# Will this change to a Trainium2 kernel pass its check?

The kernel runs 4 model parts in a row (lintf, samvit, mingru, tinystar) on the 8 cores of one Trainium2 chip. It is written with Tile and Bass and kept as a source tree under src/, which a build step joins into one file. The check builds it, runs it in the instruction-level simulator with the race detector on, and compares the outputs with a reference. The source before the change passes.

## The change

~~~diff
--- a/src/common/env.py
+++ b/src/common/env.py
@@ -12,6 +12,7 @@
     stream: Any = None
     shared: Any = None
     vectors_used: int = 0
+    split: Any = None
     y0: Any = None
     y1: Any = None
     y2: Any = None
--- a/src/common/exchange.py
+++ b/src/common/exchange.py
@@ -23,6 +23,13 @@
         inc = self.cc.remote_dma_broadcast_einops(dst, src, remote_sem=sem, repeat=pattern)
         self.cc.wait_inc(sem, inc, acquire=[dst])
         return self.cc.last_trigger
+    def gather_from(self, senders, dst_of, src, dst):
+        sem, last = self.slots.pop(0), None
+        for arm in self.env.tc.SwitchCoreId([POOL], n=ARMS):
+            me = rank_of(arm)
+            for r in range(CORES) if me in senders else ():
+                self.cc.remote_dma(dst_of(me), src, remote_sem=sem, **route(arm, (me + r) % CORES))
+            self.cc.wait_inc(sem, sum(engines_to(arm, me, r) for r in senders), acquire=[dst])
     def scatter_all(self, dst, src, pattern):
         sem = self.slots.pop(0)
         inc = self.cc.remote_dma_broadcast_einops(dst, src, remote_sem=sem, rearrange=pattern)
--- a/src/common/mm.py
+++ b/src/common/mm.py
@@ -1,3 +1,4 @@
+from src.common.types import ALU
 def contract(env, out, steps, opened=False, last=True):
     done = []
     for i, (lhs, rhs) in enumerate(steps):
@@ -9,6 +10,15 @@
     env.nc.tensor.matmul(
         out, lhsT=env.const.ident[0:n, 0:n], rhs=x, start=False, stop=late, skip_group_check=late
     )
+def split_rows(env, tenant, tag, ps, first, width):
+    nc, (rows, n) = env.nc, ps.shape
+    key = tenant.name + tag
+    if first == 0:
+        env.split[key] = [tenant.tile(f"{tag}_{part}", [rows, width]) for part in ("hi", "lo")]
+    hi, lo = (tile[:, first : first + n] for tile in env.split[key])
+    nc.scalar.copy(out=hi, in_=ps)
+    nc.vector.tensor_tensor(out=lo, in0=ps, in1=hi, op=ALU.subtract)
+    return env.split[key]
 def columns_of(env, ps, weight, moving, first=0, halves=1):
     blocks, kt = ps.shape[1], weight.shape[1]
     for i in range(blocks):
--- a/src/lintf/mlp.py
+++ b/src/lintf/mlp.py
@@ -1,34 +1,36 @@
-from src.common.mm import columns_of, contract
+from src.common.mm import add_rows, columns_of, contract, split_rows
 from src.common.norms import layer_norm
 from src.common.turn import normed_columns
-from src.common.types import ACT, ALU, F32, P
+from src.common.types import ACT, P
 from src.lintf import config as c
 def open_banks(env, plan):
     plan.ps_up = [env.arena.bank(bank, [P, c.CHUNK, c.ROWS]) for bank in c.BANKS["up"]]
     plan.ps_y = env.arena.bank(c.BANKS["y"], [c.ROWS, c.D])
-    plan.vec.open_rows(plan.ps_y[:], "b_mdown")
     for j, ps in enumerate(plan.ps_up):
         plan.vec.open_columns(ps[:], "b_mup", j * c.CHUNK)
+    plan.vec.open_rows(plan.ps_y[:], "b_mdown")
 def normed(env, plan):
     xn = layer_norm(env, plan.t, "m", [(0, plan.ps_o[:])], c.EPS, c.D)
-    plan.x1 = plan.t.tile("x1", [c.ROWS, c.D], F32)
-    open_banks(env, plan)
     plan.hm = plan.t.tile("hm", [P, c.KT, c.ROWS])
     normed_columns(
         env, c.BANKS["turn_m"], xn, lambda k: plan.hm[:, k, :], plan.vec, "g_m", "b_m", c.KT, runs=True
     )
-    env.nc.scalar.copy(out=plan.x1[:], in_=plan.ps_o[:])
+    open_banks(env, plan)
+    plan.x1 = split_rows(env, plan.t, "x1", plan.ps_o[:], 0, c.D)
 def mlp(env, plan):
     nc = env.nc
     hid = plan.t.tile("hid", [P, c.HT, c.ROWS])
     def down(j):
         steps = [(hid[:, j * c.CHUNK + i, :], plan.down[j][:, i, :]) for i in range(c.CHUNK)]
         contract(env, plan.ps_y[:], steps, opened=True, last=j == len(plan.down) - 1)
+    for part in plan.x1:
+        add_rows(env, plan.ps_y[:], part[:])
     for j, ps in enumerate(plan.ps_up):
         columns_of(env, ps, plan.up, lambda k: plan.hm[:, k, :], first=j * c.CHUNK)
         nc.scalar.activation(out=hid[:, j * c.CHUNK : (j + 1) * c.CHUNK, :], in_=ps[:], func=ACT.Gelu_apprx_tanh)
         if j:
             down(j - 1)
     down(len(plan.ps_up) - 1)
-    nc.vector.tensor_tensor(out=env.y0[:], in0=plan.ps_y[:], in1=plan.x1[:], op=ALU.add)
+def round_out(env, plan):
+    env.nc.scalar.copy(out=env.y0[:], in_=plan.ps_y[:])
 
--- a/src/lintf/qkv.py
+++ b/src/lintf/qkv.py
@@ -24,10 +24,10 @@
     contract(env, plan.ps_v[:], [(plan.h[:, k, :], w["w_v"][:, k, :]) for k in range(c.KT)], opened=True)
     plan.k = t.tile("k", [c.ROWS, c.D])
     plan.low, plan.exp = t.tile("low", [P, c.D]), t.tile("exp", [P, c.D])
+    env.nc.scalar.copy(out=plan.v[:, :, 0 : c.E], in_=plan.ps_v[:].rearrange("p (h e) -> p h e", e=c.E))
     for a in (0, c.D // 2):
         half = slice(a, a + c.D // 2)
         elu_plus_one(env, plan.k[:, half], plan.ps_k[:, half], plan.low[:, half], plan.exp[:, half])
-    env.nc.scalar.copy(out=plan.v[:, :, 0 : c.E], in_=plan.ps_v[:].rearrange("p (h e) -> p h e", e=c.E))
 def queries(env, plan):
     columns_of(env, plan.ps_q, plan.weights["w_q"], lambda k: plan.h[:, k, :])
     plan.q = plan.t.tile("q", [P, c.KT, c.ROWS])
--- a/src/mingru/gates.py
+++ b/src/mingru/gates.py
@@ -4,15 +4,18 @@
 from src.common.turn import normed_columns
 from src.common.types import ACT, ALU, F32, P
 from src.mingru import config as c
-def share_rows(env, plan):
-    xn = rms_norm(env, plan.t, "a", env.y1[:, 0 : c.D], c.EPS)
+def share_rows(env, plan, x):
+    xn = rms_norm(env, plan.t, "a", x, c.EPS)
     own = plan.t.tile("h_own", [P, c.KT, c.BLOCK])
     normed_columns(env, c.BANKS["turn_a"], xn, lambda k: own[:, k, :], plan.vec, "g_a", None, c.KT, runs=True)
     plan.h = env.shared["mg_h"]
-    sent = env.ex.gather_all(plan.h[:], own[:].rearrange("p k t -> p (k t)"), "R p f -> S p R f")
+    sent = env.ex.gather_from(
+        range(c.BLOCKS), lambda r: plan.h[:, r, :], own[:].rearrange("p k t -> p (k t)"), plan.h[:]
+    )
+    return sent
+def hand_rows(env, plan):
     plan.x = env.shared["mg_x"]
     env.ex.hand_rows(plan.x, env.y1[:, 0 : c.D], lambda r: r * c.BLOCK if r < c.BLOCKS else c.ROWS, c.BLOCK, c.PARTS)
-    return sent
 def gates(env, plan):
     nc, t = env.nc, plan.t
     half = t.tile("half", [P, 1], F32)
--- a/src/mingru/mlp.py
+++ b/src/mingru/mlp.py
@@ -1,5 +1,5 @@
 from src.common.act import twice_silu
-from src.common.mm import add_rows, contract
+from src.common.mm import add_rows, contract, split_rows
 from src.common.norms import rms_norm
 from src.common.turn import normed_columns
 from src.common.types import ALU, F32, P
@@ -16,8 +16,7 @@
     xn = rms_norm(env, t, "m", plan.ps_o[:], c.EPS)
     h = t.tile("hm", [P, c.KT, c.SLOT])
     normed_columns(env, c.BANKS["turn_m"], xn, lambda k: h[:, k, :], plan.vec, "g_m", None, c.KT, runs=True)
-    plan.x1 = t.tile("x1", [c.SLOT, c.D], F32)
-    nc.scalar.copy(out=plan.x1[:], in_=plan.ps_o[:])
+    plan.x1 = split_rows(env, t, "x1", plan.ps_o[:], 0, c.D)
     hid = t.tile("hid", [P, c.HT, c.SLOT])
     shape = [P, c.GROUP, c.SLOT]
     for j in range(c.HT // c.GROUP):
@@ -35,9 +34,13 @@
             out=hid[:, j * c.GROUP : (j + 1) * c.GROUP, :], in0=twice[:], scalar=0.5, in1=both[1][:],
             op0=ALU.mult, op1=ALU.mult,
         )
-    y = env.arena.bank(c.BANKS["down"], [c.SLOT, c.D])
-    contract(env, y[:], [(hid[:, m, :], plan.down[m // c.GROUP][:, m % c.GROUP, :]) for m in range(c.HT)])
-    nc.vector.tensor_tensor(out=env.y2[:], in0=y[:], in1=plan.x1[:], op=ALU.add)
+    y = plan.ps_y = env.arena.bank(c.BANKS["down"], [c.SLOT, c.D])
+    for i, part in enumerate(plan.x1):
+        ident = env.const.ident[0 : c.SLOT, 0 : c.SLOT]
+        nc.tensor.matmul(y[:], lhsT=ident, rhs=part[:], start=i == 0, stop=False)
+    contract(env, y[:], [(hid[:, m, :], plan.down[m // c.GROUP][:, m % c.GROUP, :]) for m in range(c.HT)], opened=True)
+def round_out(env, plan):
+    env.nc.scalar.copy(out=env.y2[:], in_=plan.ps_y[:])
 def send_out(env, plan):
     rows = env.shared["mg_out"]
     pieces = [
--- a/src/samvit/mlp.py
+++ b/src/samvit/mlp.py
@@ -1,7 +1,7 @@
-from src.common.mm import add_rows, columns_of, contract
+from src.common.mm import add_rows, columns_of, contract, split_rows
 from src.common.norms import layer_norm
 from src.common.turn import normed_columns
-from src.common.types import ACT, ALU, F32, P
+from src.common.types import ACT, P
 from src.samvit import config as c
 OWN, OTHER = slice(0, c.ROWS), slice(c.ROWS, 2 * c.ROWS)
 def open_pair_sums(env, plan, banks, bias):
@@ -31,9 +31,8 @@
     plan.hm = env.shared["sv_hm"]
     last = normed_columns(env, c.BANKS["turn_m"], xn, lambda k: plan.hm[:, 0, k, :], plan.vec, "g_m", "b_m", c.KT)
     env.ex.swap([(plan.hm[:, 1, :, :], plan.hm[:, 0, :, :])])
-    plan.x1 = plan.t.tile("x1", [c.ROWS, c.D], F32)
     for first, ps in parts:
-        env.nc.scalar.copy(out=plan.x1[:, first : first + ps.shape[1]], in_=ps)
+        plan.x1 = split_rows(env, plan.t, "x1", ps, first, c.D)
     return last
 def open_banks(env, plan):
     plan.ps_up = [env.arena.bank(bank, [P, c.CHUNK, P]) for bank in c.BANKS["up"]]
@@ -48,13 +47,16 @@
         nc.scalar.activation(out=hid[:, j * c.CHUNK : (j + 1) * c.CHUNK, :], in_=ps[:], func=ACT.Gelu_apprx_tanh)
     def steps(a, z):
         return [(hid[:, m, :], plan.down[m // c.CHUNK][:, m % c.CHUNK, a:z]) for m in range(c.HT)]
-    last = send_sums(env, plan, plan.ps_y, "y", steps)
-    plan.own = t.tile("own", [c.ROWS, c.D], F32)
     for ps, (a, z) in zip(plan.ps_y, c.WIDE):
-        nc.vector.tensor_tensor(out=plan.own[:, a:z], in0=ps[OWN, :], in1=plan.x1[:, a:z], op=ALU.add)
-    return last
+        for part in plan.x1:
+            add_rows(env, ps[OWN, :], part[:, a:z])
+    return send_sums(env, plan, plan.ps_y, "y", steps)
 def finish(env, plan):
-    env.nc.vector.tensor_tensor(out=env.y1[:], in0=plan.own[:], in1=plan.got[:], op=ALU.add)
+    for ps, (a, z) in zip(plan.ps_y, c.WIDE):
+        add_rows(env, ps[OWN, :], plan.got[:, a:z], late=True)
+def round_out(env, plan):
+    for ps, (a, z) in zip(plan.ps_y, c.WIDE):
+        env.nc.vector.tensor_copy(out=env.y1[:, a:z], in_=ps[OWN, :])
 def send_out(env, plan):
     rows = env.shared["sv_out"]
     env.ex.to_root("sv", [(lambda r: rows[r * c.ROWS : (r + 1) * c.ROWS, :], env.y1[:])])
--- a/src/samvit/qkv.py
+++ b/src/samvit/qkv.py
@@ -12,8 +12,8 @@
     vec.open_columns(plan.ps_k[:], "b_k")
     vec.open_columns(plan.ps_q[:], "b_q")
     vec.open_rows(plan.ps_v[:], "b_v")
-def normed(env, plan):
-    xn = layer_norm(env, plan.t, "a", [(0, env.y0[0 : c.ROWS, :])], c.EPS, c.SRC, c.STATS, c.REPEAT)
+def normed(env, plan, x):
+    xn = layer_norm(env, plan.t, "a", [(0, x)], c.EPS, c.SRC, c.STATS, c.REPEAT)
     plan.h = env.shared["sv_ha"]
     last = normed_columns(
         env, c.BANKS["turn_a"], xn, lambda k: plan.h[:, 0, k, :], plan.vec, "g_a", "b_a", 4, again=((4, 0), (5, 1))
--- a/src/schedule.py
+++ b/src/schedule.py
@@ -55,6 +55,7 @@
     env.y2 = h.keep("y2", [mg.SLOT, mg.D])
 def run(env):
     hand_over(env)
+    env.split = {}
     with by_hand(env), env.tc.collective(replica_groups=GROUP, shared_outs=env.shared.remote(), sems=SLOTS) as cc:
         env.ex = Exchange(env, cc)
         env.stream = Stream(env, 8)
@@ -67,97 +68,106 @@
     a.load_x(env)
     stream.run(a.first.loads)
     a.vec.clear()
-    up = a.up_loads(env)
-    stream.run(a.attention_loads(env) + up[:1])
+    stream.run(a.attention_loads(env))
     env.const = Consts(env, ts.ROWS)
     a.clear(env)
     load_table(env, ACT.Exp)
     for p in (b, d):
         p.vec.clear()
-    warm(env, 6, 10)
+    warm(env, 6, 8)
     a.first.widen()
+    lf_qkv.normed(env, a)
     lf_qkv.open_banks(env, a)
-    lf_qkv.normed(env, a)
     lf_qkv.keys_values(env, a)
     lf_state.part(env, a)
     sent = lf_state.share(env, a)
-    stream.run(up[1:] + a.down_loads(env), after=sent)
+    stream.run(a.up_loads(env) + a.down_loads(env), after=sent)
     b.load_bias(env)
     stream.run(b.vec.loads + b.attention_loads(env))
     env.const.later(env)
     lf_qkv.queries(env, a)
     lf_mix.open_bank(env, a)
+    warm(env, 6, 12)
     lf_state.total(env, a)
     lf_mix.mix(env, a)
     lf_mix.project(env, a)
     load_table(env, ACT.Gelu_apprx_tanh)
     a.vec.widen()
+    warm(env, 6, 8)
     lf_mlp.normed(env, a)
     lf_mlp.mlp(env, a)
-    b.vec.turn(sv.BANKS["vec"])
 def samvit(env, a, b, d):
     stream, g = env.stream, Mingru(env)
     g.vec.clear()
-    sv_qkv.open_banks(env, b)
-    last = sv_qkv.normed(env, b)
-    stream.run(b.up_loads(env), after=last)
+    b.vec.turn(sv.BANKS["vec"])
+    last = sv_qkv.normed(env, b, a.ps_y[0 : sv.ROWS, :])
+    lf_mlp.round_out(env, a)
+    stream.run(b.up_loads(env) + (down := b.down_loads(env))[:4], after=last)
     load_table(env, ACT.Exp)
     lf_out.send_out(env, a)
+    sv_qkv.open_banks(env, b)
     sv_attn.open_scores(env, b)
+    warm(env, 3, 6)
     sv_qkv.heads(env, b)
     sv_attn.scores(env, b)
     sv_attn.weights(env, b)
     sv_mlp.open_projection(env, b)
     sv_attn.mix(env, b)
     last = sv_mlp.project(env, b)
-    down = b.down_loads(env)
-    stream.run(down[:3], after=last)
+    stream.run(down[4:], after=last)
     load_table(env, ACT.Gelu_apprx_tanh)
     last = sv_mlp.share_normed(env, b)
-    stream.run(down[3:] + g.loads(env), after=last)
+    stream.run(g.loads(env) + d.cache_loads(env, "k_past"), after=last)
     sv_mlp.open_banks(env, b)
+    warm(env, 3, 8)
     last = sv_mlp.mlp(env, b)
-    stream.run(d.vec.loads + d.cache_loads(env, "k_past"), after=last)
+    mlp = g.mlp_loads(env)
+    stream.run(d.vec.loads + mlp[:1], after=last)
     sv_mlp.finish(env, b)
-    mingru(env, b, g, d)
-def mingru(env, b, g, d):
+    mingru(env, b, g, d, mlp)
+def mingru(env, b, g, d, mlp):
     stream = env.stream
     g.vec.turn(mg.BANKS["vec"])
     g.vec.widen()
-    sent = mg_gates.share_rows(env, g)
-    mlp = g.mlp_loads(env)
-    stream.run(mlp[:1], after=sent)
+    last = mg_gates.share_rows(env, g, b.ps_y[0][0 : mg.BLOCK, :])
+    sv_mlp.round_out(env, b)
+    stream.run(mlp[1:3], after=last)
+    mg_gates.hand_rows(env, g)
     sv_mlp.send_out(env, b)
+    warm(env, 2, 10)
     mg_gates.gates(env, g)
     sent = mg_gates.recur(env, g)
     d.place_weights(env)
-    stream.run(mlp[1:], after=sent)
-    stream.run(d.loads(env, ("w_k", "w_v", "w_q")) + d.cache_loads(env, "v_past") + d.loads(env, ("w_o", "w_up", "w_down")))
+    stream.run(mlp[3:], after=sent)
+    stream.run(d.loads(env, ("w_q", "w_k", "w_v")) + d.cache_loads(env, "v_past") + d.loads(env, ("w_o", "w_up", "w_down")))
     d.vec.turn(ts.BANKS["vec"])
     d.vec.widen()
     ts_cache.turn_keys(env, d, range(ts.DUOS))
     mg_mlp.open_projection(env, g)
     mg_mlp.project(env, g)
+    warm(env, 0, 8)
     mg_mlp.mlp(env, g)
     tinystar(env, g, d)
 def tinystar(env, g, d):
-    ts_qkv.open_banks(env, d)
-    ts_qkv.normed(env, d)
+    ts_qkv.normed(env, d, g.ps_y[0 : ts.ROWS, :])
+    mg_mlp.round_out(env, g)
     load_table(env, ACT.Exp)
     mg_mlp.send_out(env, g)
+    ts_qkv.open_banks(env, d)
+    ts_qkv.queries(env, d)
     ts_qkv.new_entries(env, d)
-    ts_qkv.queries(env, d)
     ts_cache.order_values(env, d)
     ts_attn.scores(env, d)
     ts_attn.weights(env, d)
+    ts_mlp.open_projection(env, d)
     ts_attn.mix(env, d)
-    ts_mlp.open_projection(env, d)
     ts_mlp.project(env, d)
     load_table(env, ACT.Gelu_apprx_tanh)
     ts_mlp.share_normed(env, d)
     ts_mlp.open_banks(env, d)
     for store in (lf_out.store, sv_mlp.store, mg_mlp.store):
         store(env)
+    warm(env, 0, 8)
     ts_mlp.mlp(env, d)
     ts_mlp.finish(env, d)
     ts_mlp.send_out(env, d)
--- a/src/tinystar/attn.py
+++ b/src/tinystar/attn.py
@@ -14,12 +14,15 @@
 def weights(env, plan):
     nc, t = env.nc, plan.t
     plan.pt = t.tile("pt", [P, c.CHUNKS, c.DUOS * c.LANES])
-    for i, (ps, (first, n)) in enumerate(zip(plan.s, SETS)):
+    parts = []
+    for i, (ps, (_, n)) in enumerate(zip(plan.s, SETS)):
         rows = n * c.LANES
         low = t.tile(f"low{i}", [rows, 1], F32)
         nc.vector.tensor_reduce(out=low[:], in_=ps[:], axis=FREE, op=ALU.max, negate=True)
         p, total = t.tile(f"p{i}", [rows, c.KEYS]), t.tile(f"total{i}", [rows, 1], F32)
         nc.scalar.activation(out=p[:], in_=ps[:], func=ACT.Exp, bias=low[:], accum_out=total[:])
+        parts.append((p, total, rows))
+    for i, ((p, total, rows), (first, n)) in enumerate(zip(parts, SETS)):
         nc.vector.reciprocal(out=total[:], in_=total[:])
         nc.vector.tensor_scalar(out=p[:], in0=p[:], scalar1=total[:], scalar2=None, op0=ALU.mult)
         turned = env.arena.bank(c.BANKS["pt"][i], [P, c.CHUNKS, rows], BF16)
--- a/src/tinystar/qkv.py
+++ b/src/tinystar/qkv.py
@@ -9,8 +9,7 @@
     plan.ps_q = [env.arena.bank(bank, [c.ROWS, z - a]) for bank, (a, z) in zip(c.BANKS["q"], c.WIDE)]
     for ps, (a, _) in zip(plan.ps_q, c.WIDE):
         vec.open_rows(ps[:], "b_q", a)
-def normed(env, plan):
-    x = env.y2[0 : c.ROWS, :]
+def normed(env, plan, x):
     parts = [(0, x), (c.SRC, x[:, 0 : c.D - c.SRC])]
     xn = layer_norm(env, plan.t, "a", parts, c.EPS, c.D, c.STATS, c.REPEAT)
     plan.h = plan.t.tile("h", [P, c.KT, c.ROWS])
~~~

## Review

The change reorders phases, adds gather_from with remote_dma, and keeps residuals as split hi and lo tiles. Question: what does src/common/exchange.py do for slots, gather_all, remote_dma, route and engines_to, and are these names defined there?

~~~text
$ cat -n src/common/exchange.py | sed -n '1,80p'
1	from concourse.libnrt import PhysicalAddress, get_dma_mask_from_physical, logical_to_physical_core_id
2	from src.common.types import CORES, POOL, SP
3	GROUP = [list(range(CORES))]
4	ARMS = 256
5	def rank_of(arm):
6	    return arm.logical % CORES
7	def route(arm, rank):
8	    phys = logical_to_physical_core_id(arm.logical - rank_of(arm) + rank, arm.node_id_4, trn_type="TRN2")
9	    pa = PhysicalAddress.from_phys(phys)
10	    return dict(pid=pa.pnc, routing_id=pa.rid, dma_engine_mask=get_dma_mask_from_physical(arm.pa.phys, phys))
11	def engines_to(arm, rank, sender):
12	    base = arm.logical - rank_of(arm)
13	    a, b = (logical_to_physical_core_id(base + r, arm.node_id_4, trn_type="TRN2") for r in (sender, rank))
14	    return bin(get_dma_mask_from_physical(a, b)).count("1")
15	class Exchange:
16	    def __init__(self, env, cc):
17	        self.env, self.cc, self.slots, self.pending = env, cc, list(cc.sems), {}
18	    def arms(self, engines):
19	        for arm in self.env.tc.SwitchCoreId(engines, n=ARMS):
20	            yield rank_of(arm)
21	    def gather_all(self, dst, src, pattern):
22	        sem = self.slots.pop(0)
23	        inc = self.cc.remote_dma_broadcast_einops(dst, src, remote_sem=sem, repeat=pattern)
24	        self.cc.wait_inc(sem, inc, acquire=[dst])
25	        return self.cc.last_trigger
26	    def scatter_all(self, dst, src, pattern):
27	        sem = self.slots.pop(0)
28	        inc = self.cc.remote_dma_broadcast_einops(dst, src, remote_sem=sem, rearrange=pattern)
29	        self.cc.wait_inc(sem, inc, acquire=[dst])
30	        return self.cc.last_trigger
31	    def swap(self, pairs):
32	        sem = self.slots.pop(0)
33	        for arm in self.env.tc.SwitchCoreId([POOL], n=ARMS):
34	            to = route(arm, rank_of(arm) ^ 1)
35	            for dst, src in pairs:
36	                self.cc.remote_dma(dst, src, remote_sem=sem, **to)
37	        self.cc.wait_inc(sem, 16 * len(pairs), acquire=[dst for dst, _ in pairs])
38	    def to_root(self, key, pieces):
39	        sem = self.slots.pop(0)
40	        for arm in self.env.tc.SwitchCoreId([POOL], n=ARMS):
41	            for dst_of, src in pieces:
42	                self.cc.remote_dma(dst_of(rank_of(arm)), src, remote_sem=sem, **route(arm, 0))
43	        self.pending[key] = (sem, len(pieces))
44	    def at_root(self, key, rows, out):
45	        sem, n = self.pending.pop(key)
46	        for arm in self.env.tc.SwitchCoreId([POOL, SP], n=ARMS):
47	            if rank_of(arm) == 0:
48	                self.cc.wait_inc(sem, n * sum(engines_to(arm, 0, r) for r in range(CORES)), acquire=[rows])
49	                self.env.nc.sync.dma_start(out=out, in_=rows)
50	    def hand_rows(self, dst, src, first_of, rows, parts):
51	        sem = self.slots.pop(0)
52	        def pieces(sender, owner):
53	            for first, n, at in parts:
54	                lo = max(first + n * owner, first_of(sender))
55	                hi = min(first + n * (owner + 1), first_of(sender) + rows)
56	                if lo < hi:
57	                    yield lo - first_of(sender), at + lo - first - n * owner, hi - lo
58	        for arm in self.env.tc.SwitchCoreId([POOL], n=ARMS):
59	            me = rank_of(arm)
60	            for owner in range(CORES):
61	                for a, b, n in pieces(me, owner):
62	                    self.cc.remote_dma(
63	                        dst[b : b + n, :], src[a : a + n, :], remote_sem=sem, **route(arm, owner)
64	                    )
65	            got = sum(engines_to(arm, me, r) for r in range(CORES) for _ in pieces(r, me))
66	            self.cc.wait_inc(sem, got, acquire=[dst[:]])
~~~

exchange.py lines 50 to 66 show hand_rows with remote_dma and wait_inc in the arms as in the new gather_from; gather_all at 21 to 25 returns last_trigger, while gather_from returns nothing. Question: how does src/schedule.py place env.shared, SLOTS and y0 to y2?

~~~text
$ cat -n src/schedule.py | sed -n '1,80p'
1	from src.common.consts import Consts
2	from src.common.exchange import GROUP, Exchange
3	from src.common.handover import Handover
4	from src.common.mm import warm
5	from src.common.order import by_hand, load_table
6	from src.common.stream import Stream
7	from src.common.types import ACT, P
8	from src.lintf import config as lf
9	from src.lintf import mix as lf_mix
10	from src.lintf import mlp as lf_mlp
11	from src.lintf import out as lf_out
12	from src.lintf import qkv as lf_qkv
13	from src.lintf import state as lf_state
14	from src.lintf.plan import Plan as Lintf
15	from src.mingru import config as mg
16	from src.mingru import gates as mg_gates
17	from src.mingru import mlp as mg_mlp
18	from src.mingru.plan import Plan as Mingru
19	from src.samvit import attn as sv_attn
20	from src.samvit import config as sv
21	from src.samvit import mlp as sv_mlp
22	from src.samvit import qkv as sv_qkv
23	from src.samvit.plan import Plan as Samvit
24	from src.tinystar import attn as ts_attn
25	from src.tinystar import cache as ts_cache
26	from src.tinystar import config as ts
27	from src.tinystar import mlp as ts_mlp
28	from src.tinystar import qkv as ts_qkv
29	from src.tinystar.plan import Plan as Tinystar
30	SLOTS = 15
31	def shards():
32	    return {**lf.SHARDS, **sv.SHARDS, **mg.SHARDS, **ts.SHARDS}
33	def hand_over(env):
34	    h = env.shared = Handover(env)
35	    h.receive("lf_parts", [P, 8, lf.STATE])
36	    h.receive("sv_ha", [P, 2, sv.KT, sv.ROWS])
37	    h.receive("sv_o", [sv.ROWS, sv.D])
38	    h.receive("sv_hm", [P, 2, sv.KT, sv.ROWS])
39	    h.receive("sv_y", [sv.ROWS, sv.D])
40	    h.receive("mg_h", [P, 8, mg.KT * mg.BLOCK])
41	    h.receive("mg_x", [mg.SLOT, mg.D], clear=True)
42	    h.receive("mg_g", [P, 8, mg.SLOT])
43	    h.receive("ts_h", [P, 8, ts.KT * ts.ROWS])
44	    h.receive("ts_parts", [ts.TOTAL, ts.D])
45	    h.receive("ts_out", [ts.TOTAL, ts.D])
46	    h.receive_dram("lf_out", [lf.POSITIONS, lf.D])
47	    h.receive_dram("sv_out", [sv.POSITIONS, sv.D])
48	    h.receive_dram("mg_out", [mg.ROWS, mg.D])
49	    h.keep("sv_bias", [P, sv.HEADS, 2, sv.ROWS])
50	    h.keep("sv_q", [P, sv.PAIRS, 2, sv.WINDOW], clear=True)
51	    h.keep("mg_slots", [P, 8, mg.SLOT], clear=True)
52	    h.keep("ts_q", [P, ts.DUOS, ts.LANES], clear=True)
53	    env.y0 = h.keep("y0", [lf.ROWS, lf.D])
54	    env.y1 = h.keep("y1", [sv.ROWS, sv.D])
55	    env.y2 = h.keep("y2", [mg.SLOT, mg.D])
56	def run(env):
57	    hand_over(env)
58	    with by_hand(env), env.tc.collective(replica_groups=GROUP, shared_outs=env.shared.remote(), sems=SLOTS) as cc:
59	        env.ex = Exchange(env, cc)
60	        env.stream = Stream(env, 8)
61	        a, b, d = Lintf(env), Samvit(env), Tinystar(env)
62	        lintf(env, a, b, d)
63	        samvit(env, a, b, d)
64	def lintf(env, a, b, d):
65	    stream = env.stream
66	    a.first.clear()
67	    a.load_x(env)
68	    stream.run(a.first.loads)
69	    a.vec.clear()
70	    up = a.up_loads(env)
71	    stream.run(a.attention_loads(env) + up[:1])
72	    env.const = Consts(env, ts.ROWS)
73	    a.clear(env)
74	    load_table(env, ACT.Exp)
75	    for p in (b, d):
76	        p.vec.clear()
77	    warm(env, 6, 10)
78	    a.first.widen()
79	    lf_qkv.open_banks(env, a)
80	    lf_qkv.normed(env, a)
~~~

schedule.py lines 33 to 55 place mg_h and y0 to y2, and 58 sets 15 slots. Hazards opened: PSUM banks held longer or opened later, and the gather count. Question: how do src/common/arena.py's banks and tiles place memory?

~~~text
$ cat -n src/common/arena.py | sed -n '1,48p'
1	from src.common.types import BF16, F32, P, size_of
2	KB = 1024
3	BANK = 2 * KB
4	BANKS = 8
5	ALIGN = 32
6	LIMIT = 207 * KB
7	SIZES = (
8	    ("const", 3 * KB),
9	    ("vectors", 3 * KB),
10	    ("work", 24 * KB),
11	    ("shared", 30 * KB),
12	    ("cache", 26912),
13	    ("weights_a", 48 * KB),
14	    ("weights_b", 72 * KB),
15	)
16	def _zones():
17	    zones, at = {}, 0
18	    for name, size in SIZES:
19	        zones[name] = (at, size)
20	        at += size
21	    assert at <= LIMIT, at
22	    return zones
23	ZONES = _zones()
24	def bytes_of(shape, dtype):
25	    n = size_of(dtype)
26	    for extent in shape[1:]:
27	        n *= extent
28	    return n
29	class Tenant:
30	    def __init__(self, arena, zone, name):
31	        self.arena, self.zone, self.name = arena, zone, name
32	        self.start, self.size = ZONES[zone]
33	        self.used = 0
34	    def tile(self, name, shape, dtype=BF16):
35	        at = self.used
36	        self.used += -(-bytes_of(shape, dtype) // ALIGN) * ALIGN
37	        assert self.used <= self.size, f"{self.zone}: {self.name}.{name} ends at {self.used} of {self.size}"
38	        return self.arena.sbuf.tile(list(shape), dtype, name=f"{self.name}_{name}", offset=self.start + at)
39	class Arena:
40	    def __init__(self, sbuf, psum):
41	        self.sbuf, self.psum = sbuf, psum
42	        self._serial = 0
43	    def tenant(self, zone, name):
44	        return Tenant(self, zone, name)
45	    def bank(self, first, shape, dtype=F32):
46	        assert shape[0] <= P and first * BANK + bytes_of(shape, dtype) <= BANKS * BANK, (first, shape)
47	        self._serial += 1
48	        return self.psum.tile(list(shape), dtype, name=f"bank{first}_{self._serial}", offset=first * BANK)
~~~

arena.py lines 45 to 48 open each bank at a fixed offset. schedule.py line 58 runs the phases under by_hand. Question: what does order.py contain?

~~~text
$ grep -rnE . src/common/order.py
1:from concourse import mybir
2:from src.common.types import ACTE, DVE, PE, POOL, SP
3:WAIT = mybir.DependencyInfo(mybir.DependencyClass.Sync, mybir.DependencyReason.DATA)
4:def by_hand(env):
5:    return env.tc.manual_schedule(engines={PE, DVE, ACTE, POOL, SP})
6:def load_table(env, func):
7:    s = env.const.scratch
8:    env.nc.scalar.activation(out=s[0:1, :], in_=s[0:1, :], func=func)
9:def follow(env, later, earlier):
10:    env.tc.add_manual_dep(later, earlier.ins.name, WAIT, reason="order by hand")
~~~

schedule.py 58 and order.py 4 and 5 fix the order on PE, DVE, ACTE, POOL and SP. Question: how does normed_columns in src/common/turn.py use its banks and what does it return?

~~~text
$ grep -rnE . src/common/turn.py
1:from src.common.types import ACT, ALU, BF16, P
2:def turn_blocks(env, bank, src, blocks):
3:    nc, rows = env.nc, src.shape[0]
4:    ps = env.arena.bank(bank, [P, blocks, rows], BF16)
5:    for k in range(blocks):
6:        nc.tensor.transpose(ps[:, k, :], src[:, k * P : (k + 1) * P], env.const.ident[0:rows, 0:rows])
7:    return ps
8:def scaled_out(env, out, ps, gain, bias=None, on_act=False):
9:    nc = env.nc
10:    if on_act:
11:        return nc.scalar.activation(
12:            out=out, in_=ps, func=ACT.Identity, scale=gain, bias=0.0 if bias is None else bias
13:        )
14:    if bias is None:
15:        return nc.vector.tensor_scalar(out=out, in0=ps, scalar1=gain, scalar2=None, op0=ALU.mult)
16:    return nc.vector.tensor_scalar(out=out, in0=ps, scalar1=gain, scalar2=bias, op0=ALU.mult, op1=ALU.add)
17:def normed_columns(env, banks, xn, out_of, vec, gain, bias, blocks, again=(), runs=False):
18:    nc, rows, last = env.nc, xn.shape[0], None
19:    n = -(-blocks // 2)
20:    ps = [env.arena.bank(b, [P, n, rows], BF16) for b in banks]
21:    for k in range(blocks):
22:        cols = slice(k, blocks * P, blocks) if runs else slice(k * P, (k + 1) * P)
23:        nc.tensor.transpose(ps[k % 2][:, k // 2, :], xn[:, cols], env.const.ident[0:rows, 0:rows])
24:    for k, j in [(k, k) for k in range(blocks)] + list(again):
25:        b = None if bias is None else vec.col(bias, k)
26:        last = scaled_out(env, out_of(k), ps[j % 2][:, j // 2, :], vec.col(gain, k), b, on_act=j % 2 == 1)
27:    return last
~~~

turn.py line 20 opens both banks before any result is used, so round_out may read a bank after share_rows turned into it. Question: how does src/samvit/mlp.py open the banks of ps_y?

~~~text
$ cat -n src/samvit/mlp.py | sed -n '1,62p'
1	from src.common.mm import add_rows, columns_of, contract
2	from src.common.norms import layer_norm
3	from src.common.turn import normed_columns
4	from src.common.types import ACT, ALU, F32, P
5	from src.samvit import config as c
6	OWN, OTHER = slice(0, c.ROWS), slice(c.ROWS, 2 * c.ROWS)
7	def open_pair_sums(env, plan, banks, bias):
8	    out = [env.arena.bank(bank, [P, z - a]) for bank, (a, z) in zip(banks, c.WIDE)]
9	    for ps, (a, _) in zip(out, c.WIDE):
10	        plan.vec.open_rows(ps[:], bias, a, half=True)
11	    return out
12	def send_sums(env, plan, sums, name, steps_of):
13	    sent, plan.got = plan.t.tile("sent_" + name, [P, c.D]), env.shared["sv_" + name]
14	    for i, (ps, (a, z)) in enumerate(zip(sums, c.WIDE)):
15	        contract(env, ps[:], steps_of(a, z), opened=True)
16	        last = (env.nc.vector.tensor_copy if i else env.nc.scalar.copy)(out=sent[OTHER, a:z], in_=ps[OTHER, :])
17	    env.ex.swap([(plan.got[:], sent[OTHER, :])])
18	    return last
19	def open_projection(env, plan):
20	    plan.ps_o = open_pair_sums(env, plan, c.BANKS["o"], "b_o")
21	    for ps, (a, z) in zip(plan.ps_o, c.WIDE):
22	        add_rows(env, ps[OWN, :], env.y0[OWN, a % c.SRC : a % c.SRC + z - a])
23	def project(env, plan):
24	    w = plan.weights["w_o"]
25	    return send_sums(env, plan, plan.ps_o, "o", lambda a, z: [(plan.mixed[:, k, :], w[:, k, a:z]) for k in range(c.PAIRS)])
26	def share_normed(env, plan):
27	    for ps, (a, z) in zip(plan.ps_o, c.WIDE):
28	        add_rows(env, ps[OWN, :], plan.got[:, a:z], late=True)
29	    parts = [(a, ps[OWN, :]) for ps, (a, _) in zip(plan.ps_o, c.WIDE)]
30	    xn = layer_norm(env, plan.t, "m", parts, c.EPS, c.D)
31	    plan.hm = env.shared["sv_hm"]
32	    last = normed_columns(env, c.BANKS["turn_m"], xn, lambda k: plan.hm[:, 0, k, :], plan.vec, "g_m", "b_m", c.KT)
33	    env.ex.swap([(plan.hm[:, 1, :, :], plan.hm[:, 0, :, :])])
34	    plan.x1 = plan.t.tile("x1", [c.ROWS, c.D], F32)
35	    for first, ps in parts:
36	        env.nc.scalar.copy(out=plan.x1[:, first : first + ps.shape[1]], in_=ps)
37	    return last
38	def open_banks(env, plan):
39	    plan.ps_up = [env.arena.bank(bank, [P, c.CHUNK, P]) for bank in c.BANKS["up"]]
40	    for j, ps in enumerate(plan.ps_up):
41	        plan.vec.open_columns(ps[:], "b_up", j * c.CHUNK)
42	    plan.ps_y = open_pair_sums(env, plan, c.BANKS["y"], "b_down")
43	def mlp(env, plan):
44	    nc, t = env.nc, plan.t
45	    hid = t.tile("hid", [P, c.HT, P])
46	    for j, ps in enumerate(plan.ps_up):
47	        columns_of(env, ps, plan.up, lambda k: plan.hm[:, :, k, :], first=j * c.CHUNK, halves=2)
48	        nc.scalar.activation(out=hid[:, j * c.CHUNK : (j + 1) * c.CHUNK, :], in_=ps[:], func=ACT.Gelu_apprx_tanh)
49	    def steps(a, z):
50	        return [(hid[:, m, :], plan.down[m // c.CHUNK][:, m % c.CHUNK, a:z]) for m in range(c.HT)]
51	    last = send_sums(env, plan, plan.ps_y, "y", steps)
52	    plan.own = t.tile("own", [c.ROWS, c.D], F32)
53	    for ps, (a, z) in zip(plan.ps_y, c.WIDE):
54	        nc.vector.tensor_tensor(out=plan.own[:, a:z], in0=ps[OWN, :], in1=plan.x1[:, a:z], op=ALU.add)
55	    return last
56	def finish(env, plan):
57	    env.nc.vector.tensor_tensor(out=env.y1[:], in0=plan.own[:], in1=plan.got[:], op=ALU.add)
58	def send_out(env, plan):
59	    rows = env.shared["sv_out"]
60	    env.ex.to_root("sv", [(lambda r: rows[r * c.ROWS : (r + 1) * c.ROWS, :], env.y1[:])])
61	def store(env):
62	    env.ex.at_root("sv", env.shared["sv_out"][:, :], env.outs[1][:, :])
~~~

samvit/mlp.py line 8 opens each y bank with a width from WIDE. Question: what widths do WIDE, ROWS and D have in src/samvit/config.py?

~~~text
$ cat -n src/samvit/config.py | sed -n '1,22p'
1	from src.common.types import PAIR
2	PREFIX = "samvit_"
3	POSITIONS, ROWS, WINDOW = 512, 64, 128
4	SRC, D, KT = 512, 768, 6
5	HEADS, E = 6, 64
6	PAIRS = HEADS // 2
7	HALF = HEADS // 2
8	SCALE = 0.125
9	HID, HT, CHUNK, CHUNKS = 1536, 12, 4, 3
10	EPS = 1e-6
11	BIAS_MID, BIAS_LEN = 511, 1023
12	STATS, REPEAT = ((0, 0, 256), (0, 256, 512)), 0
13	WIDE = ((0, 512), (512, 768))
14	SHARDS = {
15	    **{PREFIX + name: (None, PAIR) for name in ("w_k", "w_v", "w_q", "w_up")},
16	    **{PREFIX + name: (PAIR,) for name in ("b_k", "b_v", "b_q", "b_up")},
17	    **{PREFIX + name: (PAIR, None) for name in ("pos_bias", "w_o", "w_down")},
18	}
19	VECTORS = dict(rows=("g_a", "b_a", "b_k", "b_v", "b_q", "b_o", "g_m", "b_m", "b_up", "b_down"))
20	BANKS = dict(
21	    vec=0, turn_a=(0, 7), k=1, v=2, q=4, s=(5, 6), pt=(7, 0), mix=1, o=(2, 3), turn_m=(7, 0), up=(4, 5, 6), y=(1, 0),
22	)
~~~

samvit/mlp.py 8 with config 13 and 21 puts ps_y[1], 256 F32 or 1024 bytes, at the base of bank 0. Question: what do share_rows and gates open and read in src/mingru/gates.py, and in what shape is plan.h used?

~~~text
$ cat -n src/mingru/gates.py | sed -n '1,53p'
1	from src.common.act import twice_silu
2	from src.common.mm import contract
3	from src.common.norms import rms_norm
4	from src.common.turn import normed_columns
5	from src.common.types import ACT, ALU, F32, P
6	from src.mingru import config as c
7	def share_rows(env, plan):
8	    xn = rms_norm(env, plan.t, "a", env.y1[:, 0 : c.D], c.EPS)
9	    own = plan.t.tile("h_own", [P, c.KT, c.BLOCK])
10	    normed_columns(env, c.BANKS["turn_a"], xn, lambda k: own[:, k, :], plan.vec, "g_a", None, c.KT, runs=True)
11	    plan.h = env.shared["mg_h"]
12	    sent = env.ex.gather_all(plan.h[:], own[:].rearrange("p k t -> p (k t)"), "R p f -> S p R f")
13	    plan.x = env.shared["mg_x"]
14	    env.ex.hand_rows(plan.x, env.y1[:, 0 : c.D], lambda r: r * c.BLOCK if r < c.BLOCKS else c.ROWS, c.BLOCK, c.PARTS)
15	    return sent
16	def gates(env, plan):
17	    nc, t = env.nc, plan.t
18	    half = t.tile("half", [P, 1], F32)
19	    nc.vector.tensor_scalar(
20	        out=half[:], in0=plan.vec.col("b_f"), scalar1=c.SHIFT, scalar2=0.5, op0=ALU.add, op1=ALU.mult
21	    )
22	    ps = {}
23	    for name in ("f", "u", "y"):
24	        ps[name] = env.arena.bank(c.BANKS[name], [P, c.ROWS])
25	        steps = [
26	            (plan.weights["w_" + name][:, k, :], plan.h[:, 0 : c.BLOCKS, k * c.BLOCK : (k + 1) * c.BLOCK])
27	            for k in range(c.KT)
28	        ]
29	        contract(env, ps[name][:].rearrange("p (b t) -> p b t", b=c.BLOCKS), steps)
30	    row = [P, c.ROWS]
31	    turn, plan.keep, lose, plan.feed = (t.tile(name, row, F32) for name in ("turn", "keep", "lose", "feed"))
32	    nc.scalar.activation(out=turn[:], in_=ps["f"][:], func=ACT.Tanh, bias=half[:], scale=0.5)
33	    nc.vector.tensor_scalar(out=lose[:], in0=turn[:], scalar1=-0.5, scalar2=0.5, op0=ALU.mult, op1=ALU.add)
34	    nc.vector.tensor_scalar(out=plan.keep[:], in0=turn[:], scalar1=0.5, scalar2=0.5, op0=ALU.mult, op1=ALU.add)
35	    nc.vector.scalar_tensor_tensor(
36	        out=plan.feed[:], in0=ps["u"][:], scalar=plan.vec.col("b_u"), in1=lose[:], op0=ALU.add, op1=ALU.mult
37	    )
38	    plan.side = t.tile("side", row, F32)
39	    plan.trail = t.tile("trail", row, F32)
40	    nc.vector.tensor_tensor_scan(
41	        out=plan.trail[:], data0=plan.keep[:], data1=plan.feed[:], initial=0.0, op0=ALU.mult, op1=ALU.add
42	    )
43	    twice_silu(env, plan.side[:], ps["y"][:], t.tile("gate", row, F32)[:])
44	def recur(env, plan):
45	    slots = env.shared["mg_slots"]
46	    for first, n, at in c.PARTS:
47	        rows = slice(first, first + 8 * n)
48	        env.nc.vector.scalar_tensor_tensor(
49	            out=slots[:, :, at : at + n], in0=plan.trail[:, rows].rearrange("p (s n) -> p s n", n=n), scalar=0.5,
50	            in1=plan.side[:, rows].rearrange("p (s n) -> p s n", n=n), op0=ALU.mult, op1=ALU.mult,
51	        )
52	    plan.g = env.shared["mg_g"]
53	    return env.ex.scatter_all(plan.g[:], slots[:], "R p S f -> S p R f")
~~~

Whether a read of a tile whose bank was opened again is a wait cycle, an error or stale data is undecided. Question: which docs pages tell of pool.tile with offset and manual order?

~~~text
$ grep -rnE 'offset=N|\boffset=|manual_schedule' docs
(library or docs, not printed)
~~~

02-tile.md lines 48 to 65 tell of tile offsets and 184 to 194 of the manual order. Question: does the first write of a new tile wait for users that are written later in the kernel text, and what comes then?

~~~text
$ cat -n docs/trainium-docs/programming-models/02-tile.md | sed -n '46,68p'
(library or docs, not printed)
~~~

02-tile.md line 184 starts the manual order region. Question: what do these lines say of a hand order that data or slot waits contradict?

~~~text
$ cat -n docs/trainium-docs/programming-models/02-tile.md | sed -n '182,212p'
(library or docs, not printed)
~~~

02-tile.md 48 says of a tile placed with offset= that its first write is held back until each tile that shares bytes with it and was written before it has been used for the last time. Line 206 asks for a written order that can run; the deadlock it names is that of an instruction needing a pool slot which nothing frees but an instruction written further on for its own engine. Question: which values have BLOCK, BLOCKS, KT and the turn_a banks in src/mingru/config.py?

~~~text
$ grep -rnE . src/mingru/config.py
1:from src.common.types import ALL
2:PREFIX = "mingru_"
3:ROWS, BLOCK, BLOCKS = 320, 64, 5
4:D, KT = 512, 4
5:CHANNELS = 1024
6:NEXT, REST, FIRST_NEXT = 12, 28, 224
7:REST_AT, SLOT = 32, 60
8:PARTS = ((FIRST_NEXT, NEXT, 0), (0, REST, REST_AT))
9:HID, HT, GROUP = 1536, 12, 6
10:EPS, SHIFT = 1e-6, 1.5
11:SHARDS = {
12:    PREFIX + "w_y": (None, ALL), PREFIX + "w_u": (None, ALL), PREFIX + "w_f": (None, ALL),
13:    PREFIX + "b_u": (ALL,), PREFIX + "b_f": (ALL,),
14:}
15:VECTORS = dict(rows=("b_u", "b_f", "b_o"), runs=(("g_a", 1), ("g_m", 1)))
16:BANKS = dict(vec=3, turn_a=(3, 0), f=4, u=5, y=6, o=7, turn_m=(2, 3), gate=(4, 0), up=(5, 1), down=6)
~~~

mingru's turn_a bank 0 against samvit's ps_y[1] is the decisive hazard. Question: does the check of the changed kernel end in that cycle?

## Verdict

1. The change reads samvit's and mingru's results in PSUM for the next norm and copies them to y1 and y2 only afterwards.
2. Before, finish wrote y1 in SBUF and share_rows read y1, so samvit's y banks were free before mingru's turns.
3. Now share_rows precedes sv_mlp.round_out. samvit/config.py 13 and 21 with mlp.py 8 put ps_y[1] in bank 0, bytes 0 to 1023 (256 x 4). mingru/config.py 16 has turn_a=(3, 0); turn.py 20 opens a tile on bytes 0 to 255 (2 x 64 x 2) of bank 0, and the transpose of block 1 (turn.py 23) is its first write.
4. Per 02-tile.md 48, this transpose waits for the last use of ps_y[1], the vector copy of round_out. schedule.py 58 and order.py 4 and 5 fix the order on PE and Vector, among others. PE: block 2 stands behind block 1. Vector: the scaling of block 2 (turn.py 26, even blocks on vector) stands ahead of round_out and needs the transpose of block 2. The cycle closes across the two engines: deadlock.
5. gather_from's counts use the mask of route (exchange.py 7 to 14), its blocks 0 to 4 are what gates.py 26 reads. wait_inc's rules in lib and the timing of the early loads were not read; these stay open but weigh less.

Forecast: deadlock.

## The check

~~~text
tile_stack_lintf_samvit_mingru_tinystar.py: 38 modules, 1464 lines
E   concourse.bass_interp.DeadlockException: Deadlock detected!
E   Tile bank0_48_3573 (needed by I-3575, InstMatmult from src/common/turn.py:23) is waiting for a slot of tag 'offset=0 bytes=2048 bufs=1 align_bytes=32' of pool 'banks' (bufs=1); all of that tag's slots are held by bank0_44_3160.
E   If the tiles on a line above must be live at the same time, raise bufs= for their tag or give some of them another tag.
E   If tiles on the same bytes must be live at the same time, give one of them other bytes, for example with offset= or a larger ring window.
Core 0 deadlocked waiting for tile slot bank0_48_3573 (space=PSUM, bytes=262144, tag=Some("offset=0 bytes=2048 bufs=1 align_bytes=32_banks_98")) in I-3575
(cores stuck: [0]; every core's waits and its program are in check.log)
1 failed
~~~

## Finding the cause

The check ended in a slot deadlock: tile bank0_48 for turn.py 23 waits for bank0_44. Question: what does check.log say of the instructions that hold bank0_44 and wait on the transpose?

~~~text
$ grep -rnE 'bank0_44|bank0_48|I-357[0-9]|bank7_|mlp.py:5[0-9]' check.log
3:Core 0, ins I-3576, InstMatmult from src/common/turn.py:23 deadlocked waiting for instruction I-3575, InstMatmult from src/common/turn.py:23 to start in instruction I-3576
4:Core 0, ins I-3577, InstMatmult from src/common/turn.py:23 deadlocked waiting for instruction I-3576, InstMatmult from src/common/turn.py:23 to start in instruction I-3577
5:Core 0, ins I-3577, InstMatmult from src/common/turn.py:23 deadlocked waiting for instruction I-3575, InstMatmult from src/common/turn.py:23 to start in instruction I-3577
6:Core 0, ins I-3578, InstTensorScalarPtr from src/common/turn.py:15 deadlocked waiting for instruction I-3576, InstMatmult from src/common/turn.py:23 to complete in instruction I-3578
7:Core 0, ins I-3579, InstActivation from src/common/turn.py:11 deadlocked waiting for instruction I-3575, InstMatmult from src/common/turn.py:23 to complete in instruction I-3579
8:Core 0, ins I-3579, InstActivation from src/common/turn.py:11 deadlocked waiting for instruction I-3577, InstMatmult from src/common/turn.py:23 to complete in instruction I-3579
9:Core 0, ins I-3580, InstTensorScalarPtr from src/common/turn.py:15 deadlocked waiting for instruction I-3576, InstMatmult from src/common/turn.py:23 to complete in instruction I-3580
10:Core 0, ins I-3580, InstTensorScalarPtr from src/common/turn.py:15 deadlocked waiting for instruction I-3578, InstTensorScalarPtr from src/common/turn.py:15 to start in instruction I-3580
11:Core 0, ins I-3581, InstActivation from src/common/turn.py:11 deadlocked waiting for instruction I-3577, InstMatmult from src/common/turn.py:23 to complete in instruction I-3581
12:Core 0, ins I-3581, InstActivation from src/common/turn.py:11 deadlocked waiting for instruction I-3579, InstActivation from src/common/turn.py:11 to start in instruction I-3581
14:Core 0, ins I-3582, BassTileSwitchBlock from src/common/exchange.py:28 deadlocked waiting for instruction I-3579, InstActivation from src/common/turn.py:11 to complete in instruction I-3582
16:Core 0, ins I-3582, BassTileSwitchBlock from src/common/exchange.py:28 deadlocked waiting for instruction I-3578, InstTensorScalarPtr from src/common/turn.py:15 to complete in instruction I-3582
17:Core 0, ins I-5119, InstTensorCopy from src/samvit/mlp.py:59 deadlocked waiting for instruction I-3580, InstTensorScalarPtr from src/common/turn.py:15 to start in instruction I-5119
18:Core 0, ins I-5120, InstTensorCopy from src/samvit/mlp.py:59 deadlocked waiting for instruction I-5119, InstTensorCopy from src/samvit/mlp.py:59 to start in instruction I-5120
19:Core 0, ins I-5127, BassTileSwitchBlock from src/common/exchange.py:65 deadlocked waiting for instruction I-5119, InstTensorCopy from src/samvit/mlp.py:59 to complete in instruction I-5127
277:Core 0, ins I-6024, BassTileSwitchBlock from src/common/exchange.py:47 deadlocked waiting for instruction I-5119, InstTensorCopy from src/samvit/mlp.py:59 to complete in instruction I-6024
[cut]
~~~

Question: which lines of src use warm, so that a free bank for mingru's turn_a can be chosen?

~~~text
$ grep -rnE 'warm\(|BANKS\[.turn_a|BANKS\[.turn_m|share_rows|round_out|share_normed|turn_keys' src
src/tinystar/mlp.py:18:def share_normed(env, plan):
src/tinystar/mlp.py:22:    normed_columns(env, c.BANKS["turn_m"], xn, lambda k: own[:, k, :], plan.vec, "g_m", "b_m", c.KT, runs=True)
src/tinystar/cache.py:3:def turn_keys(env, plan, duos):
src/tinystar/qkv.py:17:        env, c.BANKS["turn_a"], xn, lambda k: plan.h[:, k, :], plan.vec, "g_a", "b_a", c.KT, runs=True
src/samvit/mlp.py:26:def share_normed(env, plan):
src/samvit/mlp.py:32:    last = normed_columns(env, c.BANKS["turn_m"], xn, lambda k: plan.hm[:, 0, k, :], plan.vec, "g_m", "b_m", c.KT)
src/samvit/mlp.py:57:def round_out(env, plan):
src/samvit/qkv.py:19:        env, c.BANKS["turn_a"], xn, lambda k: plan.h[:, 0, k, :], plan.vec, "g_a", "b_a", 4, again=((4, 0), (5, 1))
src/schedule.py:77:    warm(env, 6, 8)
src/schedule.py:90:    warm(env, 6, 12)
src/schedule.py:96:    warm(env, 6, 8)
src/schedule.py:104:    lf_mlp.round_out(env, a)
src/schedule.py:110:    warm(env, 3, 6)
src/schedule.py:119:    last = sv_mlp.share_normed(env, b)
src/schedule.py:122:    warm(env, 3, 8)
src/schedule.py:132:    last = mg_gates.share_rows(env, g, b.ps_y[0][0 : mg.BLOCK, :])
src/schedule.py:133:    sv_mlp.round_out(env, b)
src/schedule.py:137:    warm(env, 2, 10)
src/schedule.py:145:    ts_cache.turn_keys(env, d, range(ts.DUOS))
src/schedule.py:148:    warm(env, 0, 8)
src/schedule.py:153:    mg_mlp.round_out(env, g)
src/schedule.py:166:    ts_mlp.share_normed(env, d)
src/schedule.py:170:    warm(env, 0, 8)
src/common/mm.py:29:def warm(env, bank, n, width=512):
src/mingru/gates.py:7:def share_rows(env, plan, x):
src/mingru/gates.py:10:    normed_columns(env, c.BANKS["turn_a"], xn, lambda k: own[:, k, :], plan.vec, "g_a", None, c.KT, runs=True)
src/mingru/mlp.py:18:    normed_columns(env, c.BANKS["turn_m"], xn, lambda k: h[:, k, :], plan.vec, "g_m", None, c.KT, runs=True)
src/mingru/mlp.py:42:def round_out(env, plan):
src/lintf/mlp.py:16:        env, c.BANKS["turn_m"], xn, lambda k: plan.hm[:, k, :], plan.vec, "g_m", "b_m", c.KT, runs=True
src/lintf/mlp.py:34:def round_out(env, plan):
src/lintf/qkv.py:19:        env, c.BANKS["turn_a"], xn, lambda k: plan.h[:, k, :], plan.first, "g_a", "b_a", c.KT, runs=True
~~~

The log lines name samvit/mlp.py 59 (I-5119, with I-5120 behind it) as waiting for a turn.py 15 scaling (I-3580), itself waiting for a transpose behind I-3575, which closes the cycle. Question: does moving mingru's turn_a off bank 0 let the build order every slot and the outputs match?

The message names bank0_48, needed by transpose I-3575 of turn.py 23, and its holder bank0_44. By mingru/config.py 16 turn_a is (3, 0); by samvit/config.py 13 and 21 and mlp.py 8, ps_y[1] is in bank 0. schedule.py 132 turns in share_rows, and 133 reads ps_y[1] afterwards in round_out. With that message, check.log lines 3, 9, 17 and 18 give the cycle: I-3576 waits behind I-3575 on PE, the scaling I-3580 waits for I-3576, the copy I-5119 of samvit/mlp.py 59 stands behind I-3580 and the copy I-5120 behind I-5119, and bank 0 is free only after the copies. The new order of share_rows and round_out set it off; before, y1 in SBUF carried the rows. In bank 7, samvit's pt and turn_m are read before, and mingru's o and tinystar's cache come after.

~~~diff
--- a/src/mingru/config.py
+++ b/src/mingru/config.py
@@ -13,5 +13,5 @@
     PREFIX + "b_u": (ALL,), PREFIX + "b_f": (ALL,),
 }
 VECTORS = dict(rows=("b_u", "b_f", "b_o"), runs=(("g_a", 1), ("g_m", 1)))
-BANKS = dict(vec=3, turn_a=(3, 0), f=4, u=5, y=6, o=7, turn_m=(2, 3), gate=(4, 0), up=(5, 1), down=6)
+BANKS = dict(vec=3, turn_a=(3, 7), f=4, u=5, y=6, o=7, turn_m=(2, 3), gate=(4, 0), up=(5, 1), down=6)
 
~~~

The build likely gets past the slot of bank 0, the cores likely run to the end and the outputs match the reference. The wait_inc rules behind gather_from and the earlier loads were not read, so a race or a later wait is the remaining risk.

~~~text
tile_stack_lintf_samvit_mingru_tinystar.py: 38 modules, 1464 lines
Relative error of output 0 in the simulator: 2.725e-03
Relative error of output 1 in the simulator: 3.810e-03
Relative error of output 2 in the simulator: 4.899e-03
Relative error of output 3 in the simulator: 5.425e-03
1 passed
~~~

## Why

The build ends in a deadlock over a tile slot. In src/schedule.py, share_rows, which turns mingru's rows in banks 3 and 0, is written before sv_mlp.round_out, which copies samvit's ps_y[1] out of bank 0. The transpose I-3575 needs bank0_48, whose slot bank0_44 holds. In check.log I-3576 waits behind I-3575, the scaling I-3580 waits for I-3576, the copy I-5119 of samvit/mlp.py line 59 stands behind I-3580, and the copy I-5120 behind I-5119. With turn_a at (3, 7) and nothing else altered the check passed, which bears out the clash in bank 0. In these runs the build failed where mingru's turn used a bank whose samvit sums were copied by instructions written after the turn's scalings, and held where those sums were read earlier or the turn used another bank.

Read before the verdict: src/common/exchange.py:1-80, src/schedule.py:1-80, src/common/arena.py:1-48, src/samvit/mlp.py:1-62, src/samvit/config.py:1-22, src/mingru/gates.py:1-53, docs/trainium-docs/programming-models/02-tile.md:46-68, docs/trainium-docs/programming-models/02-tile.md:182-212.
